# Will this change to a Trainium2 kernel pass its check?

The kernel runs 3 model parts in a row (ast, owsm, falcon3) on the 8 cores of one Trainium2 chip. It is written with Tile and Bass and kept as a source tree under src/, which a build step joins into one file. The check builds it, runs it in the instruction-level simulator with the race detector on, and compares the outputs with a reference. The source before the change passes.

## The change

~~~diff
--- a/src/common/section.py
+++ b/src/common/section.py
@@ -1,8 +1,8 @@
 from contextlib import contextmanager
 @contextmanager
 def section(s, name, others=()):
-    end, done, s.a.touched = s.tc.alloc_semaphore("end_" + name), {}, {}
-    with s.tc.tile_critical(name=name, done=done):
+    end, done, s.a.touched = s.tc.alloc_semaphore("end_" + name.replace(" ", "_")), {}, {}
+    with s.tc.tile_critical(name=name.replace(" ", "_"), done=done):
         yield
         lines = (s.pe, s.act, s.dve, s.pool)
         for line in lines:
--- a/src/schedule.py
+++ b/src/schedule.py
@@ -67,16 +67,13 @@
         s.exchange = Exchange(s, handle, names)
         pieces = ast_plan.pieces(ins) + owsm_plan.pieces(ins) + falcon_plan.pieces(ins)
         s.stream = Stream(tc, s.sp, s.pe, a.touch, pieces)
-        with section(s, "ast"):
-            mark, made, clean = ast(s)
-        with section(s, "owsm", [y0.done()]):
-            marks = owsm_layer.attention(s, mark, clean, y0)
+        with section(s, "ast and attention", [y0.done()]):
+            halves, made, clean = ast(s)
+            marks = owsm_layer.attention(s, halves, clean, y0)
         y0.store(outs[0])
-        with section(s, "branches"):
+        with section(s, "branches and hidden units", [y1.done()]):
             mark = owsm_layer.branches(s, *marks, made)
-        with section(s, "hidden"):
             hid = hidden.run(s, falcon_norm.gain(s, falcon_norm.send(s, mark)))
-        with section(s, "down", [y1.done()]):
             y1.send(hid)
             res = down.residual(s, y1.rows, y1.got)
             y1.arrive()
~~~

## Review

The change merges five critical sections into two. This look is to find out what src/common/section.py does at the end of a section and which semaphores it increments.

~~~text
$ cat -n src/common/section.py | sed -n '1,60p'
1	from contextlib import contextmanager
2	@contextmanager
3	def section(s, name, others=()):
4	    end, done, s.a.touched = s.tc.alloc_semaphore("end_" + name), {}, {}
5	    with s.tc.tile_critical(name=name, done=done):
6	        yield
7	        lines = (s.pe, s.act, s.dve, s.pool)
8	        for line in lines:
9	            line.eng.drain().then_inc(end, 1)
10	        for sem, value, tensors in others:
11	            done[(sem, value)] = list(tensors)
12	        done[(end, len(lines))] = [t[:] for t in (*s.a.touched.values(), s.a.psum)]
~~~

This look is to find out in src/schedule.py what each section passes to the next.

~~~text
$ cat -n src/schedule.py | sed -n '1,80p'
1	from src.ast import config as ast_config
2	from src.ast import layer as ast_layer
3	from src.ast import norm as ast_norm
4	from src.ast import plan as ast_plan
5	from src.common import setup
6	from src.common.arena import BF, T
7	from src.common.exchange import CORES, Exchange
8	from src.common.section import section
9	from src.common.state import State
10	from src.common.stream import Stream
11	from src.falcon3 import config as falcon_config
12	from src.falcon3 import down, hidden
13	from src.falcon3 import norm as falcon_norm
14	from src.falcon3 import plan as falcon_plan
15	from src.owsm import config as owsm_config
16	from src.owsm import edges
17	from src.owsm import layer as owsm_layer
18	from src.owsm import norm as owsm_norm
19	from src.owsm import plan as owsm_plan
20	from src.owsm import positions
21	from src.owsm import taps
22	class Result:
23	    def __init__(self, s, name, width):
24	        self.s, self.name, self.width = s, name, width
25	        self.rows, self.home = s.nc.dram_tensor(name, [640, width], BF, addr_space="Shared"), s.tc.alloc_semaphore(name + "_home")
26	    def send(self, after):
27	        self.got, gone = self.s.exchange.gather(self.name, self.rows[:, :], self.s.a["y_bf"][0:T, 0:self.width], "R t d -> S (R t) d", after)
28	        self.s.free.give("y_bf", gone)
29	    def arrive(self):
30	        self.s.pool.wait(self.got)
31	        self.s.nc.gpsimd.drain().then_inc(self.home, 1)
32	    def done(self):
33	        return self.home, 1, [self.rows[:, :]]
34	    def store(self, out):
35	        s = self.s
36	        s.nc.sync.dma_start(out=out[:, :], in_=self.rows[:, :], max_dma_last_dim=2048, cond=s.core(s.sp) == 0)
37	def ast(s):
38	    x, loaded = s.a["y_bf"], setup.begin(s)
39	    halves = [(loaded, ast_norm.stats(s, x)(b, loaded)) for b in range(2)]
40	    clean, made, hankel = [], [], []
41	    def columns():
42	        for i, c in enumerate(s.cols[1:]):
43	            c.turn(s.ident, ast_config.TURN_BANKS[i])
44	        clean.append(edges.clear(s))
45	    def first():
46	        setup.rest(s)
47	        hankel.append(positions.load(s))
48	    def diagonals(l):
49	        made.append(taps.build(s, l, ast_config.LAYERS))
50	    def bias():
51	        s.toeplitz = positions.flip(s, hankel[0])
52	    def nothing():
53	        pass
54	    for l in range(ast_config.LAYERS):
55	        others = [bias if l else first, nothing if l else columns, lambda: diagonals(l)]
56	        each = owsm_norm.stats(s) if l == ast_config.LAYERS - 1 else ast_norm.stats(s, s.a["x"])
57	        halves = ast_layer.run(s, l, x, halves, others, each)
58	        x = s.a["x"]
59	    return halves, made[-1], clean[0]
60	def run(tc, ins, outs):
61	    s = State(tc, ins, outs)
62	    nc, a = s.nc, s.a
63	    y0, y1 = Result(s, "y0", 768), Result(s, "y1", 1024)
64	    names = ast_config.EXCHANGES + owsm_config.EXCHANGES + falcon_config.EXCHANGES
65	    shared = [a[n][:] for n in ("hall", "recv", "edges", "fall", "fgot", "fout")] + [y0.rows[:, :], y1.rows[:, :]]
66	    with nc.allow_low_precision("bf16 matmul operands"), tc.collective(replica_groups=CORES, shared_outs=shared, sems=2 * len(names)) as handle:
67	        s.exchange = Exchange(s, handle, names)
68	        pieces = ast_plan.pieces(ins) + owsm_plan.pieces(ins) + falcon_plan.pieces(ins)
69	        s.stream = Stream(tc, s.sp, s.pe, a.touch, pieces)
70	        with section(s, "ast"):
71	            mark, made, clean = ast(s)
72	        with section(s, "owsm", [y0.done()]):
73	            marks = owsm_layer.attention(s, mark, clean, y0)
74	        y0.store(outs[0])
75	        with section(s, "branches"):
76	            mark = owsm_layer.branches(s, *marks, made)
77	        with section(s, "hidden"):
78	            hid = hidden.run(s, falcon_norm.gain(s, falcon_norm.send(s, mark)))
79	        with section(s, "down", [y1.done()]):
80	            y1.send(hid)
~~~

This look is to find out which files make up the source tree, so that the code of each merged section can be opened.

~~~text
$ wc -l src/*
    1 src/NAME
   30 src/ast/attend.py
    7 src/ast/config.py
   42 src/ast/feed.py
   13 src/ast/layer.py
   39 src/ast/norm.py
   15 src/ast/output.py
   24 src/ast/plan.py
   84 src/ast/project.py
  206 src/build.py
   56 src/common/arena.py
   96 src/common/attention.py
   15 src/common/consts.py
   20 src/common/exchange.py
   34 src/common/fold.py
   18 src/common/hidden.py
   36 src/common/norm.py
   38 src/common/order.py
   12 src/common/section.py
   31 src/common/setup.py
   17 src/common/state.py
   48 src/common/stream.py
   48 src/common/tokens.py
   52 src/common/vectors.py
    7 src/common/warm.py
    5 src/falcon3/config.py
   41 src/falcon3/down.py
   32 src/falcon3/hidden.py
   37 src/falcon3/norm.py
    8 src/falcon3/plan.py
    9 src/main.py
   26 src/owsm/attend.py
   10 src/owsm/config.py
   32 src/owsm/edges.py
   26 src/owsm/layer.py
   29 src/owsm/local.py
   41 src/owsm/merge.py
   42 src/owsm/mlp.py
   49 src/owsm/norm.py
   17 src/owsm/output.py
   27 src/owsm/plan.py
   21 src/owsm/positions.py
   78 src/owsm/project.py
   10 src/owsm/taps.py
   47 src/owsm/unit.py
   88 src/schedule.py
 1664 total
~~~

A section ends with a drain on pe, act, dve and pool, each adding 1 to its end semaphore; s.a.touched is reset at the start. Hazards: memory placed per section, lost drains between phases, y0 or y1 completion. The question now: how does src/common/arena.py place tiles and what does touch record, so that lost section ends can be judged?

~~~text
$ cat -n src/common/arena.py | sed -n '1,56p'
1	from concourse import mybir
2	BF, F32 = mybir.dt.bfloat16, mybir.dt.float32
3	BASE, END = 16512, 229344
4	P, T, C = 128, 80, 8
5	def size(shape, dtype):
6	    n = 1
7	    for d in shape[1:]:
8	        n *= d
9	    return -(-n * (2 if dtype == BF else 4) // 32) * 32
10	def plan(entries, at):
11	    out = {}
12	    for name, shape, dtype in entries:
13	        out[name] = (at, shape, dtype)
14	        at += size(shape, dtype)
15	    return out, at
16	FIXED, AT = plan([
17	    ("ident", [P, P], BF), ("flip", [P, P], BF), ("cols", [P, 384], F32), ("cols16", [P, 32], BF), ("rows", [P, 1024], BF), ("qrows", [P, 640], BF),
18	    ("stats", [P, 64], F32), ("small", [P, 64], F32), ("roots", [P, 16], BF), ("rootb", [P, 2, 320], BF), ("biases", [P, 16], F32), ("x", [P, 1024], F32), ("y_bf", [P, 1024], BF),
19	    ("xhat", [P, 1024], BF), ("xmine", [P, 8 * T], BF), ("hmine", [P, 8, T], BF), ("yt", [P, 8, T], BF), ("hall", [P, C, 6 * T], BF), ("send", [P, 672], BF),
20	    ("recv", [P, C * 84], BF), ("vrow", [P, 192], BF), ("hidt", [P, 24, T], BF), ("spare", [P, 640], BF),
21	], BASE)
22	ATTEND, ATTEND_END = plan([
23	    ("hallk", [P, 6, C * T], BF), ("qt", [P, 2, 640], BF), ("kt", [P, 2, 640], BF), ("v", [P, 5, 192], BF), ("prob", [P, 3, 640], BF), ("probt", [P, 2, 5, P], BF),
24	], AT)
25	OWSM, OWSM_END = plan([
26	    ("hloc", [P, 8, T], BF), ("aext", [P, 8, 82], BF), ("uext", [P, 8, 86], BF), ("edge", [P, 2, 40], BF), ("edges", [P, 10, 2, 40], BF),
27	    ("valid", [P, 96], BF), ("pick", [P, 2, 96], BF), ("gated", [P, 8, 82], BF), ("pair", [P, 16, 82], BF), ("merged", [P, 16, T], BF),
28	    ("taps", [P, 40, P], BF), ("mtaps", [P, 48, P], BF),
29	], ATTEND_END)
30	OVER = [
31	    plan([("raw", [P, 2, P], F32)], FIXED["hidt"][0]), plan([("u32", [P, 1024], F32)], FIXED["hidt"][0]), plan([("biased", [P, 2, 640], F32)], FIXED["hidt"][0]),
32	    plan([("mixn", [P, 672], BF)], FIXED["send"][0]), plan([("toeplitz", [P, 2, 1152], BF)], OWSM["pair"][0]), plan([("hankel", [P, 2, 1152], BF)], OWSM["mtaps"][0] + 7680),
33	    plan([("stage", [P, 3, P], BF)], OWSM["gated"][0]),
34	    plan([("fall", [P, C, 8 * T], BF), ("fh", [P, 16, 96], BF), ("fsilu", [P, 2, 384], F32), ("fhid", [P, 8, 96], BF)], ATTEND["hallk"][0]),
35	    plan([("fpart", [P, 2048], BF), ("fgot", [P, C, 256], BF), ("fres", [P, 256], BF), ("ffin", [P, 256], BF), ("fout", [P, C, 256], BF)], OWSM["taps"][0]),
36	]
37	RING = OWSM_END
38	PLAN = FIXED | ATTEND | OWSM
39	for over, _ in OVER:
40	    PLAN = PLAN | over
41	assert FIXED["hidt"][0] + size([P, 1280], F32) <= AT and OVER[-2][1] <= ATTEND_END and OVER[-1][1] <= OWSM_END
42	class Arena:
43	    def __init__(self, tc):
44	        self.nc = tc.nc
45	        self.slab = self.nc.alloc_sbuf_tensor("arena", [P, (END - self.nc.sbuf_base) // 2 - 64], BF)
46	        self.psum = self.nc.alloc_psum_tensor("banks", [P, 8, 512], F32)
47	        self.t = {name: self.nc.alloc_sbuf_tensor_at(name, shape, dtype, offset=at) for name, (at, shape, dtype) in PLAN.items()}
48	        self.touched = {}
49	    def __getitem__(self, name):
50	        return self.touch(self.t[name])
51	    def touch(self, tensor):
52	        return self.touched.setdefault(tensor.name, tensor)
53	    def bank(self, b, width, n=1):
54	        return self.psum[:, b:b + n, 0:width] if n > 1 else self.psum[:, b, 0:width]
55	    def bank_bf(self, b, width):
56	        return self.psum[:, b, 0:width // 2].bitcast(BF)
~~~

Arena offsets are fixed at lines 16 to 38 and independent of sections; hidt and pair, among others, carry overlays at lines 31 to 35. How does src/common/order.py count waits?

~~~text
$ cat -n src/common/order.py | sed -n '1,38p'
1	class Line:
2	    def __init__(self, tc, eng, name):
3	        self.eng, self.sem, self.n, self.seen = eng, tc.alloc_semaphore(name), 0, {}
4	    def step(self, inst):
5	        inst.then_inc(self.sem, 1)
6	        self.n += 1
7	        return self, self.n
8	    def last(self):
9	        return self, self.n
10	    def wait(self, *marks):
11	        for by, n in marks:
12	            if n > self.seen.get(by, 0):
13	                self.eng.wait_ge(by.sem, n)
14	                self.seen[by] = n
15	class Loads:
16	    def __init__(self, tc, name):
17	        self.sem, self.n = tc.alloc_semaphore(name), 0
18	    def start(self, dma):
19	        dma.then_inc(self.sem, 16)
20	        self.n += 16
21	    def all(self):
22	        return self, self.n
23	class Arrival:
24	    def __init__(self, handle):
25	        self.handle, self.sem, self.n = handle, handle.sem, 0
26	    def add(self, n):
27	        self.n += n
28	        return self, self.n
29	class Credits:
30	    def __init__(self):
31	        self.users = {}
32	    def take(self, *lines, of):
33	        for name in of:
34	            marks = self.users.pop(name, ())
35	            for line in lines:
36	                line.wait(*marks)
37	    def give(self, name, *marks):
38	        self.users[name] = [*self.users.get(name, ()), *marks]
~~~

Line.wait at order.py lines 10 to 14 skips marks already seen. Which calls in src/owsm/layer.py take the marks from the AST phase?

~~~text
$ cat -n src/owsm/layer.py | sed -n '1,26p'
1	from src.owsm import attend, edges, local, merge, mlp, norm, output, project, unit
2	from src.owsm.config import LOADS
3	def attention(s, halves, clean, y0):
4	    after = [mark for mark, _ in halves]
5	    got, hloc = norm.run(s, halves)
6	    x_ready = norm.residual(s, after)
7	    folded, biases = project.prepare(s)
8	    cleared = project.clear(s)
9	    unit_marks, gate = unit.project(s, hloc)
10	    s.stream.allow(LOADS[0], unit_marks[0])
11	    centred = unit.centre(s, unit_marks)
12	    ready = project.keys_and_queries(s, got, folded, biases, cleared)
13	    relayed = project.relay(s, got)
14	    own = unit.turn(s, centred)
15	    edges_got = edges.gather(s, [*own, gate], clean)
16	    y0.send(after)
17	    s.dve.wait(clean, s.toeplitz)
18	    extended = []
19	    arrived = attend.run(s, ready, relayed, {6: lambda: extended.append(edges.extend(s, edges_got))})
20	    s.stream.allow(LOADS[1], s.exchange.left("scatter_o"))
21	    y0.arrive()
22	    return arrived, extended[0], x_ready
23	def branches(s, arrived, extended, x_ready, taps):
24	    loc = local.run(s, extended, taps)
25	    att = output.run(s, arrived)
26	    return mlp.run(s, merge.run(s, att, loc, x_ready))
~~~

layer.py lines 4 to 21 take the AST marks (halves) into norm.run, norm.residual and y0.send; project, unit and stream receive later marks. Which tiles and banks does src/owsm/norm.py touch, and behind which waits?

~~~text
$ cat -n src/owsm/norm.py | sed -n '1,49p'
1	from concourse import mybir
2	from src.common import norm, warm
3	from src.common.arena import T
4	from src.owsm.config import KT, TURN_BANKS, WARM_BANK, WARM_NORM, XT
5	ALU, ACT = mybir.AluOpType, mybir.ActivationFunctionType
6	def stats(s):
7	    y = s.a["y_bf"][0:T]
8	    def each(b, mark):
9	        if b == 0:
10	            norm.stat(s, 0, y[:, 0:256], mark)
11	            mark = norm.stat(s, 1, y[:, 0:256], mark)
12	            return norm.stat(s, 2, y[:, 256:384], mark)
13	        return norm.stat(s, 3, y[:, 384:768], mark)
14	    return each
15	def run(s, halves):
16	    nc, a = s.nc, s.a
17	    y = a["y_bf"][0:T]
18	    warm.keep(s, WARM_BANK, WARM_NORM)
19	    root = norm.moments(s, 4, halves[-1][1])
20	    halves = norm.turn(s, TURN_BANKS, XT, norm.centre(s, y, 128 * XT, root))
21	    s.free.take(s.dve, s.act, of=["xmine"])
22	    copied, got = [], []
23	    for i, (ps, mark) in enumerate(halves):
24	        c = slice(240 * i, 240 * i + 240)
25	        line, copy = ((s.dve, nc.vector.tensor_copy), (s.act, nc.scalar.copy))[i]
26	        line.wait(mark)
27	        copied.append(line.step(copy(a["xmine"][:, c].rearrange("p (k t) -> p k t", t=T), ps)))
28	        arrival, sent = s.exchange.gather("gather_o" + "ab"[i], a["hall"][:, :, c], a["xmine"][:, c], "R p f -> S p R f", [copied[i]])
29	        s.free.give("xmine", sent)
30	        got.append(arrival)
31	    marks = [None, None]
32	    for half, line in ((0, s.dve), (1, s.act)):
33	        line.wait(halves[half][1], copied[0], copied[1])
34	        for k in range(KT):
35	            if k % XT // 3 == half:
36	                src, g, b = halves[half][0][:, k % 3, :], s.cols[1].col("g_g", k), s.cols[1].col("b_g", k)
37	                if half == 0:
38	                    marks[0] = s.dve.step(nc.vector.tensor_scalar(a["hloc"][:, k, :], src, g, b, ALU.mult, ALU.add))
39	                else:
40	                    marks[1] = s.act.step(nc.scalar.activation(a["hloc"][:, k, :], src, ACT.Identity, bias=b, scale=g))
41	    s.table("gelu_apprx_tanh")
42	    for i, b in enumerate(TURN_BANKS):
43	        s.free.give(b, marks[i])
44	    return got, marks
45	def residual(s, after):
46	    nc, a = s.nc, s.a
47	    s.pool.wait(*after)
48	    s.pool.step(nc.gpsimd.tensor_copy(a["x"][0:T, 0:768], a["y_bf"][0:T, 0:768]))
49	    return s.pool.step(nc.gpsimd.tensor_copy(a["x"][0:T, 768:1024], a["y_bf"][0:T, 0:256]))
~~~

norm.py lines 47 to 49 overwrite x on pool after halves. The halves marks gate most of the attention entry. This look is to find out in src/common/tokens.py what each half mark covers, in particular the last reads and writes of x and y_bf.

~~~text
$ cat -n src/common/tokens.py | sed -n '1,48p'
1	from concourse import mybir
2	from src.common.arena import T
3	ALU = mybir.AluOpType
4	class Product:
5	    def __init__(self, s, banks, back, tiles, bias):
6	        self.s, self.nc, self.banks, self.back, self.half = s, s.nc, banks, back, tiles // 2
7	        s.pe.wait(s.rows.ready())
8	        s.free.take(s.pe, of=banks)
9	        for m in range(tiles):
10	            self.matmul(m, s.rows.row(bias, 128 * m, 128), s.rows.pick(bias, T), start=m % self.half == 0)
11	    def matmul(self, m, lhsT, rhs, start=False, stop=False):
12	        b, j = divmod(m, self.half)
13	        out = self.s.a.bank(self.banks[b], self.half * T)[:, T * j:T * j + T]
14	        return self.nc.tensor.matmul(out, lhsT, rhs, start=start, stop=stop, skip_group_check=True)
15	    def add(self, weights, rhs):
16	        for m in range(2 * self.half):
17	            mm = self.matmul(m, weights(m), rhs)
18	        return mm
19	    def finish(self, terms, each, last=False):
20	        s, nc, a, w = self.s, self.nc, self.s.a, 128 * self.half
21	        out = a["y_bf"] if last else a["x"]
22	        if last:
23	            s.free.take(s.dve, of=["y_bf"])
24	        copied, done = [], []
25	        s.free.take(s.dve, s.act, of=["yt"])
26	        for b, line in enumerate((s.dve, s.act)):
27	            for m in range(self.half * b, self.half * (b + 1)):
28	                for i, (weights, rhs) in enumerate(terms):
29	                    mm = self.matmul(m, weights(m), rhs, stop=i == len(terms) - 1)
30	            self.mark = s.pe.step(mm)
31	            line.wait(self.mark)
32	            copy = nc.vector.tensor_copy if line is s.dve else nc.scalar.copy
33	            copied.append(line.step(copy(a["yt"][:, self.half * b:self.half * (b + 1), :].rearrange("p m t -> p (m t)"), a.bank(self.banks[b], self.half * T))))
34	            s.free.give(self.banks[b], copied[b])
35	        for b in range(2):
36	            s.pe.wait(copied[b])
37	            s.free.take(s.pe, of=[self.back[b]])
38	            ps = a.bank_bf(self.back[b], w)[0:T]
39	            for j in range(self.half):
40	                mm = nc.tensor.transpose(ps[:, 128 * j:128 * j + 128], a["yt"][:, self.half * b + j, :], a["ident"][:])
41	            turned = s.pe.step(mm)
42	            s.dve.wait(turned)
43	            c = slice(w * b, w * b + w)
44	            added = s.dve.step(nc.vector.tensor_tensor(out[0:T, c], a["x"][0:T, c], ps, ALU.add))
45	            s.free.give(self.back[b], added)
46	            done.append((added, each(b, added)))
47	        s.free.give("yt", turned)
48	        return done
~~~

tokens.py line 44 makes each half a DVE mark behind its pe transposes. Open on the second seam: overlays fall, fh, fsilu, fhid laid from hallk on and fpart to fout laid from taps on. What does src/falcon3/norm.py wait on?

~~~text
$ cat -n src/falcon3/norm.py | sed -n '1,37p'
1	from concourse import mybir
2	from src.common import norm
3	from src.common.arena import C, T
4	from src.falcon3.config import FIRST, KT, N, TURN_BANKS, XT
5	ALU, ACT = mybir.AluOpType, mybir.ActivationFunctionType
6	SUM = 56
7	def send(s, after):
8	    nc, a, y = s.nc, s.a, s.a["y_bf"][0:T]
9	    s.act.wait(*after)
10	    s.act.wait(s.act.step(nc.scalar.activation(a["u32"][0:T], y, ACT.Square, accum_out=norm.col(s, SUM))))
11	    s.act.wait(s.act.step(nc.scalar.activation(norm.col(s, SUM + 1), norm.col(s, SUM), ACT.Ln, bias=norm.col(s, norm.EPS6), scale=1.0 / 1024)))
12	    root = s.act.step(nc.scalar.activation(norm.col(s, SUM + 1), norm.col(s, SUM + 1), ACT.Exp, scale=-0.5))
13	    s.table("silu")
14	    s.dve.wait(root, *after)
15	    s.free.take(s.dve, of=["xhat"])
16	    marks = [s.dve.step(nc.vector.tensor_scalar(a["xhat"][0:T, 512 * i:512 * i + 512], y[:, 512 * i:512 * i + 512], norm.col(s, SUM + 1), None, ALU.mult)) for i in range(2)]
17	    s.free.take(s.dve, of=["xmine"])
18	    (ps, mark), = norm.turn(s, TURN_BANKS[:1], XT, marks)
19	    s.dve.wait(mark)
20	    copied = s.dve.step(nc.vector.tensor_copy(a["xmine"][:].rearrange("p (t k) -> p t k", k=XT), ps.rearrange("p k t -> p t k")))
21	    s.free.give(TURN_BANKS[0], copied)
22	    got, sent = s.exchange.gather("gather_f", a["fall"][:], a["xmine"][:], "R p f -> S p R f", [copied])
23	    s.free.give("xmine", sent)
24	    return got
25	def gain(s, got):
26	    nc, a = s.nc, s.a
27	    tokens = a["fall"][:].rearrange("p c (t k) -> p (c t) k", k=XT)[:, FIRST:FIRST + N, :]
28	    assert FIRST + N == C * T
29	    marks = []
30	    for k in range(KT):
31	        line, out, src, g = (s.act if k % 3 == 2 else s.dve), a["fh"][:, k, :], tokens[:, :, k % XT], s.cols[2].col("fg", k)
32	        line.wait(got)
33	        if line is s.act:
34	            marks.append(line.step(nc.scalar.activation(out, src, ACT.Copy, scale=g)))
35	        else:
36	            marks.append(line.step(nc.vector.tensor_scalar(out, src, g, None, ALU.mult)))
37	    return marks
~~~

The hidden step now follows branches with no boundary. This look is to find out in src/falcon3/hidden.py which engines write fsilu and fhid, which banks are taken, and which marks these writes wait for.

~~~text
$ cat -n src/falcon3/hidden.py | sed -n '1,32p'
1	from concourse import mybir
2	from src.common import warm
3	from src.falcon3.config import GATE_BANKS, HID, KT, LAST, N, UP_BANKS, WARM_BANK, WARM_GATHER
4	ALU, ACT = mybir.AluOpType, mybir.ActivationFunctionType
5	def run(s, gained):
6	    nc, a, ready = s.nc, s.a, []
7	    warm.keep(s, WARM_BANK, WARM_GATHER[0])
8	    s.stream.allow(LAST, s.pe.last())
9	    warm.keep(s, WARM_BANK, WARM_GATHER[1])
10	    s.free.take(s.pe, of=GATE_BANKS + UP_BANKS)
11	    for k in range(KT):
12	        s.pe.wait(gained[k])
13	        for i in range(2):
14	            for b, name in ((GATE_BANKS[i], "gate"), (UP_BANKS[i], "up")):
15	                w = s.stream.get(f"{name}{k // 4}")
16	                for m in range(4):
17	                    f = 512 * i + 128 * m
18	                    mm = nc.tensor.matmul(a.bank(b, 4 * N)[:, N * m:N * m + N], w[:, k % 4, f:f + 128], a["fh"][:, k, :], start=k + m == 0, stop=k == KT - 1, skip_group_check=True)
19	            mark = s.pe.step(mm)
20	            if k == KT - 1:
21	                ready.append(mark)
22	        if k % 4 == 3:
23	            s.stream.done(f"up{k // 4}", mark)
24	    marks = []
25	    for i in range(2):
26	        s.act.wait(ready[i])
27	        s.dve.wait(ready[i], s.act.step(nc.scalar.activation(a["fsilu"][:, i], a.bank(GATE_BANKS[i], 4 * N), ACT.Silu)))
28	        done = s.dve.step(nc.vector.tensor_tensor(a["fhid"][:, 4 * i:4 * i + 4, :].rearrange("p m t -> p (m t)"), a["fsilu"][:, i], a.bank(UP_BANKS[i], 4 * N), ALU.mult))
29	        s.free.give(GATE_BANKS[i], done)
30	        s.free.give(UP_BANKS[i], done)
31	        marks += [done] * (HID // 2)
32	    return marks
~~~

The down step now follows hidden with no boundary, and its tiles are laid from taps on. This look is to find out in src/falcon3/down.py who writes fpart, fgot, fres and fout, and behind which marks.

~~~text
$ cat -n src/falcon3/down.py | sed -n '1,41p'
1	import concourse.bass as bass
2	from concourse import mybir
3	from src.common.order import Loads
4	from src.falcon3.config import DOWN_BANKS, FIRST, HID, N, SUM_BANK
5	ALU = mybir.AluOpType
6	def run(s, hid):
7	    nc, a = s.nc, s.a
8	    s.free.take(s.pe, of=DOWN_BANKS)
9	    def product(c, k):
10	        w = s.stream.get(f"fdown{k // 2}")
11	        return nc.tensor.matmul(a.bank(DOWN_BANKS[c], 512)[0:N], a["fhid"][:, k, :], w[:, k % 2, 512 * c:512 * c + 512], start=k == 0, stop=k == HID - 1)
12	    s.pe.wait(*hid[0:4])
13	    for k in range(4):
14	        for c in range(4):
15	            product(c, k)
16	    s.pe.wait(*hid[4:8])
17	    sent = []
18	    for c in range(4):
19	        for k in range(4, HID):
20	            mm = product(c, k)
21	        line, copy = ((s.dve, nc.vector.tensor_copy), (s.act, nc.scalar.copy))[c % 2]
22	        line.wait(s.pe.step(mm))
23	        sent.append(line.step(copy(a["fpart"][0:N, 512 * c:512 * c + 512], a.bank(DOWN_BANKS[c], 512)[0:N])))
24	    return s.exchange.scatter("scatter_f", a["fgot"][0:N], a["fpart"][0:N], "R t (S c) -> S t R c", sent)[0]
25	def residual(s, y1, got):
26	    loads = Loads(s.tc, "fres")
27	    s.sp.wait(got)
28	    loads.start(s.nc.sync.dma_start(out=s.a["fres"][0:N], in_=y1[FIRST:FIRST + N, bass.ds((s.core(s.sp) % 4) * 256, 256)]))
29	    return loads.all()
30	def finish(s, got, res):
31	    nc, a, ps = s.nc, s.a, s.a.bank(SUM_BANK, 256)[0:N]
32	    one = a["ident"][0:N, 0:N]
33	    s.free.take(s.pe, of=[SUM_BANK])
34	    s.pe.wait(res)
35	    nc.tensor.matmul(ps, one, a["fres"][0:N], start=True, stop=False)
36	    s.pe.wait(got)
37	    for r in range(8):
38	        mm = nc.tensor.matmul(ps, one, a["fgot"][0:N, r, :], start=False, stop=r == 7)
39	    s.dve.wait(s.pe.step(mm))
40	    done = s.dve.step(nc.vector.tensor_copy(a["ffin"][0:N], ps))
41	    return s.exchange.gather("result", a["fout"][0:N], a["ffin"][0:N], "R t c -> S t R c", [done])[0]
~~~

The mark from owsm mlp.run is what falcon3 norm.send receives. This look is to find out in src/owsm/mlp.py what that mark covers.

~~~text
$ cat -n src/owsm/mlp.py | sed -n '1,42p'
1	from concourse import mybir
2	from src.common import hidden, norm, warm
3	from src.common.arena import T
4	from src.owsm import merge
5	from src.owsm.config import D, KT, TURN_BANKS, UP_BANKS, WARM_BANK, WARM_MLP
6	ALU, ACT = mybir.AluOpType, mybir.ActivationFunctionType
7	def normed(s, halves):
8	    nc, a, x = s.nc, s.a, s.a["x"][0:T]
9	    root = norm.moments(s, 2, halves[-1][1])
10	    halves = norm.turn(s, TURN_BANKS, KT, norm.centre(s, x, D, root))
11	    s.free.take(s.dve, s.act, of=["hmine"])
12	    marks = []
13	    for i, (ps, mark) in enumerate(halves):
14	        line = (s.dve, s.act)[i]
15	        line.wait(mark)
16	        for k in range(4):
17	            out, g, b = a["hmine"][:, 4 * i + k, :], s.cols[1].col("g_m", 4 * i + k), s.cols[1].col("b_m", 4 * i + k)
18	            if i == 0:
19	                done = s.dve.step(nc.vector.tensor_scalar(out, ps[:, k, :], g, b, ALU.mult, ALU.add))
20	            else:
21	                done = s.act.step(nc.scalar.activation(out, ps[:, k, :], ACT.Identity, bias=b, scale=g))
22	            marks.append(done)
23	        s.free.give(TURN_BANKS[i], done)
24	    s.table("silu")
25	    return marks
26	def run(s, halves):
27	    nc, a = s.nc, s.a
28	    for i, b in enumerate(UP_BANKS):
29	        hidden.open_bank(s, b, "b_mup", 512 * i, 4, lambda lo: s.rows.pick("b_mup", T, lo))
30	    warm.keep(s, WARM_BANK, WARM_MLP)
31	    ready = normed(s, halves)
32	    marks = hidden.add_banks(s, UP_BANKS, 4, lambda k, m: s.stream.get(f"mup{k // 2}")[:, k % 2, 128 * m:128 * m + 128], [a["hmine"][:, k, :] for k in range(KT)], ready)
33	    s.stream.done("mup3", marks[-1])
34	    s.free.take(s.act, of=["hidt"])
35	    silu = {}
36	    for i, b in enumerate(UP_BANKS):
37	        s.act.wait(marks[i])
38	        done = s.act.step(nc.scalar.activation(a["hidt"][:, 4 * i:4 * i + 4, :].rearrange("p m t -> p (m t)"), a.bank(b, 320), ACT.Silu))
39	        s.free.give(b, done)
40	        silu |= {4 * i + m: done for m in range(4)}
41	    s.table("natural_log_exp")
42	    return [mark for mark, _ in merge.tail(s, "mdown", a["hidt"], silu, range(16), lambda b, mark: None, last=True)]
~~~

hidden.py and down.py chain their writes of fsilu, fhid and fpart to ready and hid marks; send's u32 write waits for the mlp marks behind the hidt reads; y1.got gates fres. src/ast/attend.py, src/owsm/local.py and src/owsm/merge.py stay unread. Does the changed kernel pass its check?

## Verdict

1. The change merges five sections into two. The end drains vanish at AST to attention, branches to hidden and hidden to down. Arena offsets stay.
2. First seam. tokens.py 44 makes each half a DVE mark behind PE. norm.py 47 leads pool through it, so the overwrite of x follows AST.
3. Banks and xhat, xmine, y_bf use credits that outlive sections (order.py 29 to 38); the AST bank numbers were not seen.
4. Second seam: send's u32 waits for the mlp marks. fall, fh, fsilu and fhid overlay attention tiles behind the remaining boundary; got marks the arrival of fall, fh follows got, fsilu and fhid follow ready.
5. Third seam, weighed most: fpart, fgot and fres lie on taps. They follow hid, and peers send only after gather_f from this core; fres waits for y1.got. The taps readers, likely in local.py on PE, precede the mlp marks; open but small.
6. Semaphores: four drains reach each end value; y0 and y1 home get one increment each.
7. The expected result is a pass.

Forecast: passes.

## The check

~~~text
tile_stack_ast_owsm_falcon3.py: 44 modules, 1500 lines
Relative error of output 0 in the simulator: 4.431e-03
Relative error of output 1 in the simulator: 5.516e-03
Relative error of output 2 in the simulator: 6.318e-03
1 passed
~~~

## What the pass rests on

The changed kernel passed, with all three outputs compared. The second seam rests on the act wait at falcon3/norm.py line 9, since act squares y_bf at line 10. Which lines of src/owsm/merge.py write y_bf in tail, and does act already wait for them?

~~~text
$ cat -n src/owsm/merge.py | sed -n '1,41p'
1	from src.common import norm
2	from src.common.arena import T
3	from src.common.tokens import Product
4	from src.owsm.config import BACK_BANKS, KT, MERGE_BANKS, MERGE_TAPS, SUM_BANKS
5	ORDER = (1, 0)
6	def run(s, att, loc, x_ready):
7	    nc, a = s.nc, s.a
8	    ready = {0: att, 1: loc}
9	    copied = {}
10	    for h in ORDER:
11	        s.pe.wait(*ready[h])
12	        for b, k0, n in ((MERGE_BANKS[h][0], 0, 6), (MERGE_BANKS[h][1], 6, 2)):
13	            s.free.take(s.pe, of=[b])
14	            for k in range(k0, k0 + n):
15	                f = 8 * h + k
16	                out = a.bank(b, T * n)[:, T * (k - k0):T * (k - k0) + T]
17	                nc.tensor.matmul(out, a["ident"][:], a["pair"][:, f, 1:T + 1], start=True, stop=False)
18	                for j in range(MERGE_TAPS):
19	                    mm = nc.tensor.matmul(out, a["mtaps"][:, MERGE_TAPS * f + j, :], a["pair"][:, f, j:j + T], start=False, stop=j == MERGE_TAPS - 1)
20	            mark = s.pe.step(mm)
21	            line, copy = (s.dve, nc.vector.tensor_copy) if n == 6 else (s.act, nc.scalar.copy)
22	            line.wait(mark)
23	            done = line.step(copy(a["merged"][:, 8 * h + k0:8 * h + k0 + n, :].rearrange("p k t -> p (k t)"), a.bank(b, T * n)))
24	            s.free.give(b, done)
25	            copied |= {8 * h + k: done for k in range(k0, k0 + n)}
26	    s.dve.wait(x_ready)
27	    return tail(s, "merge", a["merged"], copied, [8 * h + k for h in ORDER for k in range(8)], lambda b, mark: norm.stat(s, b, a["x"][0:T, 512 * b:512 * b + 512], mark))
28	def tail(s, weights, lhs, ready, order, each, last=False):
29	    product, terms = Product(s, SUM_BANKS, BACK_BANKS, KT, "b_" + weights), []
30	    for i, k in enumerate(order):
31	        s.pe.wait(ready[k])
32	        w, rhs = s.stream.get(f"{weights}{k // 4}"), lhs[:, k, :]
33	        if i < 12:
34	            mm = product.add(lambda m: w[:, k % 4, 128 * m:128 * m + 128], rhs)
35	            if k % 4 == 3:
36	                s.stream.done(f"{weights}{k // 4}", s.pe.step(mm))
37	        else:
38	            terms.append((lambda m, w=w, k=k: w[:, k % 4, 128 * m:128 * m + 128], rhs))
39	    marks = product.finish(terms, each, last)
40	    s.stream.done(f"{weights}{order[-1] // 4}", product.mark)
41	    return marks
~~~

merge.py line 39 hands on the marks of Product.finish, whose y_bf adds run on dve (tokens.py 42 to 44), while act waits at tokens.py 31 for the product only. Does the run fail when falcon3/norm.py line 9 is taken out?

The wait at line 9 of src/falcon3/norm.py makes act wait for both dve marks of mlp.run before it squares y_bf. With the boundary between branches and hidden gone, nothing else read orders that read: act waited at tokens.py line 31 for the product and copied yt, while pe still transposes yt and dve adds into y_bf at line 44. Without the wait, act should read y_bf beside or ahead of these adds, and the race detector should stop the run with a RaceCondition on y_bf.

~~~diff
--- a/src/falcon3/norm.py
+++ b/src/falcon3/norm.py
@@ -6,7 +6,6 @@
 SUM = 56
 def send(s, after):
     nc, a, y = s.nc, s.a, s.a["y_bf"][0:T]
-    s.act.wait(*after)
     s.act.wait(s.act.step(nc.scalar.activation(a["u32"][0:T], y, ACT.Square, accum_out=norm.col(s, SUM))))
     s.act.wait(s.act.step(nc.scalar.activation(norm.col(s, SUM + 1), norm.col(s, SUM), ACT.Ln, bias=norm.col(s, norm.EPS6), scale=1.0 / 1024)))
     root = s.act.step(nc.scalar.activation(norm.col(s, SUM + 1), norm.col(s, SUM + 1), ACT.Exp, scale=-0.5))
~~~

The build should succeed and the run should stop with a RaceCondition between the act Square read of y_bf at src/falcon3/norm.py line 9 or 10 and the dve add at src/common/tokens.py line 44.

~~~text
tile_stack_ast_owsm_falcon3.py: 44 modules, 1499 lines
E   concourse.bass_interp.WorkerRaceCondition: Worker process crashed during simulation: 1 (exit code 1), 2 (exit code 1), 3 (exit code 1), 4 (exit code 1), 5 (exit code 1), 6 (exit code 1), 7 (exit code 1), 8 (exit code 1)
E   Worker 1 raised bass_rust.RaceCondition: Single-core race (core 0)
E   READ(timed_kernel/y_bf_106) without proper synchronization with prior op WRITE(timed_kernel/y_bf_106) which is DVE instruction #325, but this READ is only synchronized with DVE instructions through #323.
E   Prior Instruction I-3893 : DVE TensorTensor wait:S[pe]>=271 out=[dt.bfloat16@timed_kernel/y_bf_106_set:[[1024, 80], [1, 512]]] in=[dt.float32@timed_kernel/x_105_set:[[1024, 80], [1, 512]], dt.bfloat16@banks_set+4096:[[8192, 80], [1, 512]]] op=AluOpType.add  update:S[dve]++1 layer=timed_kernel
E   Current Instruction I-3901 : ACT Activation out=[dt.float32@timed_kernel/u32_136_set:[[1024, 80], [1, 1024]], dt.float32@timed_kernel/stats_100_set+56:[[64, 80], [1, 1]]] in=[dt.bfloat16@timed_kernel/y_bf_106_set:[[1024, 80], [1, 1024]], 0, 1, 0] func=ActivationFunctionType.Square  update:S[act]++1 layer=timed_kernel
E   Prior WRITE AP: PhysicalAccessPattern(ap=[[1024, 80], [1, 512]], offset=0, dtype=dt.bfloat16, dynamic_ap_info=None, memref='timed_kernel/y_bf_106', memsetref='timed_kernel/y_bf_106_set', shape_register=None, bass_ap=None)
E   Current READ AP: PhysicalAccessPattern(ap=[[1024, 80], [1, 1024]], offset=0, dtype=dt.bfloat16, dynamic_ap_info=None, memref='timed_kernel/y_bf_106', memsetref='timed_kernel/y_bf_106_set', shape_register=None, bass_ap=None)
E   Shadow view of prior WRITE:1995
E   Shadow view of current READ:1996
E   Prior Instruction Traceback:
E     File "test_sim_stack_ast_owsm_falcon3.py", line 1161, in test_tile_stack_ast_owsm_falcon3
E       _rtest()
E     File "test_sim_stack_ast_owsm_falcon3.py", line 867, in test_tile_stack_ast_owsm_falcon3
E       _ret = tile_stack_ast_owsm_falcon3_kernel(tc, ins, outs)
E     File "src/main.py:9, in tile_stack_ast_owsm_falcon3_kernel
E       schedule__run(tc, ins, outs)
E     File "src/schedule.py:75, in schedule__run
E       mark = owsm_layer__branches(s, *marks, made)
E     File "src/owsm/layer.py:26, in owsm_layer__branches
E       return owsm_mlp__run(s, owsm_merge__run(s, att, loc, x_ready))
E     File "src/owsm/mlp.py:42, in owsm_mlp__run
E       return [mark for mark, _ in owsm_merge__tail(s, "mdown", a["hidt"], silu, range(16), lambda b, mark: None, last=True)]
E     File "src/owsm/merge.py:39, in owsm_merge__tail
E       marks = product.finish(terms, each, last)
E     File "src/common/tokens.py:44, in finish
E       added = s.dve.step(nc.vector.tensor_tensor(out[0:common_arena__T, c], a["x"][0:common_arena__T, c], ps, common_tokens__ALU.add))
E   Current Instruction Traceback:
E     File "test_sim_stack_ast_owsm_falcon3.py", line 1161, in test_tile_stack_ast_owsm_falcon3
E       _rtest()
E     File "test_sim_stack_ast_owsm_falcon3.py", line 867, in test_tile_stack_ast_owsm_falcon3
E       _ret = tile_stack_ast_owsm_falcon3_kernel(tc, ins, outs)
E     File "src/main.py:9, in tile_stack_ast_owsm_falcon3_kernel
E       schedule__run(tc, ins, outs)
E     File "src/schedule.py:76, in schedule__run
E       hid = falcon3_hidden__run(s, falcon3_norm__gain(s, falcon3_norm__send(s, mark)))
E     File "src/falcon3/norm.py:9, in falcon3_norm__send
E       s.act.wait(s.act.step(nc.scalar.activation(a["u32"][0:common_arena__T], y, falcon3_norm__ACT.Square, accum_out=common_norm__col(s, falcon3_norm__SUM))))
E   caused by RuntimeError: in instruction I-3901: OpDebugInfo(OpDebugInfoData { op_name: None, tensorizer_id: None, filename: Some("tile_stack_ast_owsm_falcon3.py"), lineno: Some(946), bass_funcname: Some("falcon3_norm__send"), kernel_name: Some("test_tile_stack_ast_owsm_falcon3:timed_kernel"), 
E   (The other workers' errors are in this exception's `raised`, and on stderr.)
1 failed
~~~

## Why

The change removes the boundary between branches and hidden. At that seam, src/falcon3/norm.py line 9 makes act wait for the dve marks that mlp.run returns before its Square reads y_bf; dve writes y_bf at src/common/tokens.py line 44. The changed kernel passed with that wait. With line 9 taken out, the run stopped in a RaceCondition: the Square read of y_bf was synchronized with dve only through instruction 323, while the prior write was 325. This isolates that one wait; the runs do not isolate the waits at the other two removed seams or the credits. To carry away: in the source before the change and in the version that passed, act's Square of y_bf came behind a wait for the dve marks, and the merged section without that wait raced.

Read before the verdict: src/common/section.py:1-60, src/schedule.py:1-80, src/common/arena.py:1-56, src/common/order.py:1-38, src/owsm/layer.py:1-26, src/owsm/norm.py:1-49, src/common/tokens.py:1-48, src/falcon3/norm.py:1-37, src/falcon3/hidden.py:1-32, src/falcon3/down.py:1-41, src/owsm/mlp.py:1-42.
